# Will this change to a Trainium2 kernel pass its check?

The kernel runs 3 model parts in a row (loftr, citri, dsdec) on the 8 cores of one Trainium2 chip. It is written with Tile and Bass and kept as a source tree under src/, which a build step joins into one file. The check builds it, runs it in the instruction-level simulator with the race detector on, and compares the outputs with a reference. The source before the change passes.

## The change

~~~diff
--- a/src/common/exchange.py
+++ b/src/common/exchange.py
@@ -7,6 +7,12 @@
             cc.wait_inc(recv, inc, acquire=[dst])
         return cc.last_trigger
 GATHER = dict(repeat="R p f -> S p R f")
+def probe(k, i, sem, value):
+    pool = k.nc.gpsimd
+    for arm in pool.switch_core_id(n=CHIP_ARMS):
+        pool.wait_ge(sem, value)
+        pool.remote_sem_update(remote_sem=getattr(k.pair, f"dbg{i}"), local_sem=k.sent.dbg, **target(arm, arm.logical % 8 ^ 1))
+    pool.wait_ge(getattr(k.pair, f"dbg{i}"), 16)
 def to_partner(k, ready, dst, src, there, credit=None, more=None):
     pool = k.nc.gpsimd
     for arm in pool.switch_core_id(n=CHIP_ARMS):
--- a/src/common/kernel.py
+++ b/src/common/kernel.py
@@ -19,7 +19,7 @@
         self.ring = [tc.alloc_semaphore(f"ring{i}") for i in range(RING)]
         self.go = tc.alloc_semaphore("go")
         self.small, self.fin, self.mark = sems("small", SMALL), sems("fin", SECTIONS), sems("mark", MARKS)
-        self.far, self.sent, self.own = sems("far", ROWS, fresh=True), sems("sent", ROWS + " pair"), sems("own", "y0 y1")
-        self.pair = sems("pair", "credit h3 parts", fresh=True)
+        self.far, self.sent, self.own = sems("far", ROWS, fresh=True), sems("sent", ROWS + " pair dbg"), sems("own", "y0 y1")
+        self.pair = sems("pair", "credit h3 parts dbg0 dbg1 dbg2 dbg3 dbg4", fresh=True)
         self.y1 = tc.nc.dram_tensor("y1_every", [1024, 1024], BF)
 
--- a/src/schedule.py
+++ b/src/schedule.py
@@ -3,7 +3,7 @@
 from src.citri import norm as norm2
 from src.citri import out as out2
 from src.citri import plan as plan2
-from src.common import consts, rows, stream
+from src.common import consts, exchange, rows, stream
 from src.common.kernel import START
 from src.common.sections import close, section, solo
 from src.dsdec import cache, context, final, latent, scores, vectors, weights
@@ -68,17 +68,22 @@
         wo, up, rest = load.weights(k, "w_o", "w_mup", "w_mdown")
         stream.run(k, plan1.WO, [wo, load3.cache(k, 0), *stream.pieces(up), load3.cache(k, 1), *stream.pieces(rest)])
         n = load2.taps(k, n)
-        n = conv.diagonals(k, n, range(8))
-        n = down.begin(k, n)
+        pool = n
         n = state.total(k, n)
+        exchange.probe(k, 0, k.pe, n.pe)
         n = query.mix(k, n)
         n = o = oproj.run(k, n)
+        exchange.probe(k, 1, k.pe, n.pe)
+        n2 = conv.diagonals(k, pool, range(8))
+        n2 = down.begin(k, n2)
+        n = n._replace(pool=n2.pool)
         late = []
         def more(n):
             late.extend((n.pe, ((0, 7, n.act - 1, 0),)))
             return cache.turned(k, n, 1, late[1])
         n = mlp.norm(k, n, *between(k, 0, (3, 4, 0, 0)), more)
         n = mlp.up(k, n)
+        exchange.probe(k, 2, k.pe, n.pe)
         n = cache.copied(k, n, 1, late[1], late[0], alone=True)
         vectors.vectors(k)
         n = vectors.turn(k, n)
@@ -87,11 +92,13 @@
         stream.run(k, plan2.WDOWN, load2.second(k, o.pe))
         stream.run(k, plan3.WUK, [load3.keys(k), *load3.queries(k)])
         down.bias(k)
+        exchange.probe(k, 3, k.pe, n.pe)
         n, ready = conv.edges(k, n)
         n = load2.columns(k, vectors.columns(k, n, 2), 3)
         n = conv.run(k, n, ready)
         c = n.pe
         n = norm2.bias(k, vectors.blank(k, n))
+        exchange.probe(k, 4, k.pe, c)
         k.nc.gpsimd.nop().then_inc(k.mark.begun, 1)
         pe, one, two = [], ((4, 6, n.act + 5, 0),), []
         def fill(i, n):
~~~

## Review

The change adds five probes on the Pool queue between partner cores and moves conv.diagonals and down.begin after oproj.run. The order of the moved pieces is set in src/schedule.py. Which steps stand around the moved lines?

~~~text
$ cat -n src/schedule.py | sed -n '1,80p'
1	from src.citri import conv, down, gate, pair, up
2	from src.citri import load as load2
3	from src.citri import norm as norm2
4	from src.citri import out as out2
5	from src.citri import plan as plan2
6	from src.common import consts, rows, stream
7	from src.common.kernel import START
8	from src.common.sections import close, section, solo
9	from src.dsdec import cache, context, final, latent, scores, vectors, weights
10	from src.dsdec import down as down3
11	from src.dsdec import load as load3
12	from src.dsdec import mlp as mlp3
13	from src.dsdec import oproj as oproj3
14	from src.dsdec import plan as plan3
15	from src.dsdec import query as query3
16	from src.loftr import kv, load, mlp, norm, oproj, out, query, state
17	from src.loftr import plan as plan1
18	def first(k):
19	    with section(k, "state", "01234567", plan1.STATE, ("state", 4, "ssend")):
20	        load.start(k)
21	        n = consts.fixed(k, START)
22	        n = kv.counts(k, state.blank(k, n))
23	        k.nc.tensor.wait_ge(k.dve, 1)
24	        consts.warm(k, 3, 38)
25	        n = g = norm.gains(k, n)
26	        consts.warm(k, 3, 8)
27	        n = s = norm.stats(k, n, 0)
28	        n = r = norm.rows(k, n, 0, s.act)
29	        consts.warm(k, 3, 24)
30	        n, ready = norm.blocks(k, n, 0, r.pe, g.act)
31	        n = s = norm.stats(k, n, 1)
32	        n = p = kv.first(k, n, 0, ready)
33	        n = u = norm.rows(k, n, 1, s.act)
34	        n = m = kv.low(k, n, 0, p.pe)
35	        n, ready = norm.blocks(k, n, 1, u.pe, g.act)
36	        n = e = kv.power(k, n, 0, m.dve)
37	        k.nc.tensor.wait_ge(k.pool, 3)
38	        n = p = kv.second(k, n, 0, ready)
39	        n = m = kv.low(k, n, 1, p.pe)
40	        n = kv.keys(k, n, 0, e.act)
41	        n = p = kv.first(k, n, 1)
42	        n = e = kv.power(k, n, 1, m.dve)
43	        n = kv.values(k, n, 0, p.pe)
44	        n = p = kv.second(k, n, 1)
45	        f = n
46	        n = kv.keys(k, n, 1, e.act)
47	        n = kv.values(k, n, 1, p.pe)
48	        consts.warm(k, 5, 4)
49	        kv.state(k, f, 0, k.mark.state)
50	        n = kv.state(k, n, 1, k.mark.state)
51	        n = query.project(k, n)
52	        n = load.columns(k, n)
53	        n = oproj.begin(k, n)
54	        n = consts.means(k, n)
55	        close(k, n, "state")
56	    return n
57	def between(k, b, bank):
58	    before = []
59	    def wait(n):
60	        before.append(n.pe)
61	        return cache.turned(k, n, b, (bank,))
62	    return wait, lambda n: cache.copied(k, n, b, (bank,), before[0], alone=True)
63	def second(k, n):
64	    a = k.a
65	    with section(k, "dense", "4567", plan1.DENSE + plan2.DENSE, ("begun", 1, "h3 y0r"), ("norm3", 1, "wup", "0123")):
66	        k.nc.sync.wait_ge(k.dve, n.dve)
67	        n = mlp.bias(k, n)
68	        wo, up, rest = load.weights(k, "w_o", "w_mup", "w_mdown")
69	        stream.run(k, plan1.WO, [wo, load3.cache(k, 0), *stream.pieces(up), load3.cache(k, 1), *stream.pieces(rest)])
70	        n = load2.taps(k, n)
71	        n = conv.diagonals(k, n, range(8))
72	        n = down.begin(k, n)
73	        n = state.total(k, n)
74	        n = query.mix(k, n)
75	        n = o = oproj.run(k, n)
76	        late = []
77	        def more(n):
78	            late.extend((n.pe, ((0, 7, n.act - 1, 0),)))
79	            return cache.turned(k, n, 1, late[1])
80	        n = mlp.norm(k, n, *between(k, 0, (3, 4, 0, 0)), more)
~~~

The change extends src/common/exchange.py by probe. How do the existing exchanges use remote_sem_update, target, sent and wait_ge?

~~~text
$ cat -n src/common/exchange.py | sed -n '1,21p'
1	from src.common.cores import CHIP_ARMS, engines, target
2	EVERY = [list(range(8))]
3	def broadcast(tc, *moves):
4	    with tc.collective(replica_groups=EVERY, shared_outs=[dst for dst, _, _ in moves], sems=len(moves)) as cc:
5	        incs = [cc.remote_dma_broadcast_einops(dst, src, remote_sem=recv, **pattern) for (dst, src, pattern), recv in zip(moves, cc.sems)]
6	        for (dst, _, _), recv, inc in zip(moves, cc.sems, incs):
7	            cc.wait_inc(recv, inc, acquire=[dst])
8	        return cc.last_trigger
9	GATHER = dict(repeat="R p f -> S p R f")
10	def to_partner(k, ready, dst, src, there, credit=None, more=None):
11	    pool = k.nc.gpsimd
12	    for arm in pool.switch_core_id(n=CHIP_ARMS):
13	        other = target(arm, arm.logical % 8 ^ 1)
14	        assert engines(arm, arm.logical % 8 ^ 1) == 16
15	        for sem, value in ready:
16	            pool.wait_ge(sem, value)
17	        pool.remote_dma(dst, src, remote_sem=there, local_sem=k.sent.pair, **other)
18	        if credit:
19	            pool.remote_sem_update(remote_sem=credit, local_sem=k.sent.pair, **other)
20	        if more:
21	            more(arm)
~~~

These lines showed k.sent.pair in src/common/exchange.py lines 10 to 21, and the order in src/schedule.py lines 65 to 80. Hazards opened: Pool counts after the move, shared sent.dbg, Pool blocking on a partner. Which engine, counts and tiles does src/citri/conv.py use?

~~~text
$ cat -n src/citri/conv.py | sed -n '1,42p'
1	from src.citri.config import CONV_N, FIRST, ORDER, OWN_IN, OWN_OUT, TAPS
2	from src.common.ops import OP, spread
3	from src.common.gemm import product
4	BANKS = (0, 1, 7)
5	def diagonals(k, n, blocks):
6	    k.nc.gpsimd.wait_ge(k.act, n.act)
7	    for b in blocks:
8	        taps = k.a.vc2[:, 0:88].rearrange("p (j b) -> p j b", b=8)[:, :, b]
9	        k.nc.gpsimd.affine_select(out=k.a.diag[:, b], in_=spread(taps, 2, 128), compare_op=OP.is_equal, fill=0.0, base=0,
10	                                  pattern=[[0, TAPS], [-1, 128]], channel_multiplier=1).then_inc(k.pool, 1)
11	    return n._replace(pool=n.pool + len(blocks))
12	def edges(k, n):
13	    nc, a = k.nc, k.a
14	    early, late = (128, 6, 2), (122, 6, 3)
15	    for engine, sem, h, (first, m, e) in ((nc.gpsimd, k.pool, 0, early), (nc.gpsimd, k.pool, 0, late), (nc.vector, k.dve, 1, early), (nc.gpsimd, k.pool, 1, late)):
16	        cols = a.y0c[:, 2 * h:2 * h + 2, first:first + m]
17	        engine.wait_ge(*((k.act, n.act) if h else (k.dve, n.dve)))
18	        engine.tensor_scalar(cols, cols, a.edge[:, e:e + 1], None, OP.mult).then_inc(sem, 1)
19	    at = 0
20	    for first, m in OWN_IN:
21	        nc.gpsimd.tensor_copy(a.y0o[:, :, at:at + m], a.y0c[:, :, first:first + m]).then_inc(k.pool, 1)
22	        at += m
23	    ready = (((k.pool, n.pool + 2),), ((k.pool, n.pool + 3), (k.dve, n.dve + 1)))
24	    return n._replace(dve=n.dve + 1, pool=n.pool + 5), ready
25	def run(k, n, ready):
26	    nc, a = k.nc, k.a
27	    for s, b in enumerate(ORDER):
28	        for sem, value in ready[s // 4] if s % 4 == 0 else ():
29	            nc.tensor.wait_ge(sem, value)
30	        out = a.f32(BANKS[s // 3])[:, (s % 3) * CONV_N:(s % 3 + 1) * CONV_N]
31	        ins = product(k, out, ((a.diag[:, b, j, :], a.y0c[:, b % 4, FIRST + j:FIRST + j + CONV_N]) for j in range(TAPS)))
32	        if s in (2, 5, 7):
33	            ins.then_inc(k.pe, 1)
34	            n = n._replace(pe=n.pe + 1)
35	    return n
36	def parts(a, i):
37	    out, at, m = [], 0, (3, 3, 2)[i]
38	    bank = a.f32(BANKS[i])[:, 0:m * CONV_N].rearrange("p (b c) -> p b c", b=m)
39	    for first, n in OWN_OUT:
40	        out.append((bank[:, :, first:first + n], slice(3 * i, 3 * i + m), slice(at, at + n), m))
41	        at += n
42	    return out
~~~

The file showed conv.diagonals on gpsimd waiting for k.act, writing a.diag from a.vc2 with eight k.pool increments, and conv.edges counting from n.pool at lines 23 and 24. Which Pool work, semaphores and tiles does down.begin use?

~~~text
$ cat -n src/citri/down.py | sed -n '1,78p'
1	from src.citri.config import NEXT, SUM, VEC
2	from src.citri.pair import HALF
3	from src.citri.plan import WDOWN
4	from src.common import stream
5	from src.common.gemm import block, product
6	from src.common.ops import AF, OP
7	W, BANK = 14, 5
8	def begin(k, n):
9	    a = k.a
10	    k.nc.gpsimd.memset(a.pat[:, 0:6], 1.0).then_inc(k.pool, 1)
11	    k.nc.gpsimd.memset(a.pat[:, 6:7], 128.0).then_inc(k.pool, 1)
12	    k.nc.gpsimd.memset(a.pat[:, 7:14], 0.0).then_inc(k.pool, 1)
13	    return n._replace(pool=n.pool + 3)
14	def bias(k):
15	    k.nc.sync.dma_start(out=k.a.brow[0:1, 0:2, :].rearrange("o i c -> o (i c)"), in_=k.ins["citri_b_down0"].rearrange("(o c) -> o c", o=1)).then_inc(k.small.bdown, 16)
16	def rows(k, n, act):
17	    nc, a = k.nc, k.a
18	    out = [a.f32(BANK)[:, o * W:o * W + W] for o in range(8)]
19	    def piece(i):
20	        nc.tensor.wait_ge(k.act, act + i + 1)
21	        for o in range(8):
22	            ins = nc.tensor.matmul(out[o], block(a.wdown, i, o), a.hid2[:, i, :, NEXT.start:SUM + 1:2], start=False, stop=i == 7, skip_group_check=True)
23	        return ins
24	    def between(o):
25	        if o == 0:
26	            stream.wait(nc.tensor, k, WDOWN)
27	            nc.tensor.wait_ge(k.small.bdown, 16)
28	            nc.tensor.wait_ge(k.act, act)
29	            for i in range(8):
30	                nc.tensor.matmul(out[i], a.brow[:, i // 4, i % 4 * 128:i % 4 * 128 + 128], a.pat[:], start=i == 0, stop=False, skip_group_check=True)
31	        elif o > 1:
32	            piece(o - 2)
33	        if o == 7:
34	            piece(6)
35	            piece(7).then_inc(k.pe, 1)
36	    return between
37	def partial(k, n, blocks, act):
38	    nc, a = k.nc, k.a
39	    for i, o in enumerate(blocks):
40	        out = a.f32(o % 4)[:, 0:128]
41	        if o >= 4:
42	            nc.tensor.wait_ge(k.act, act + o - 3)
43	        product(k, out, ((block(a.wdown, i, o), a.hid2[:, i, 1, 0:128]) for i in range(8))).then_inc(k.pe, 1)
44	        at = VEC["b_down"] + o
45	        bias = a.vc2[:, at:at + 1]
46	        (nc.scalar if o < 5 else nc.vector).wait_ge(k.pe, n.pe + i + 1)
47	        if o < 5:
48	            nc.scalar.activation(out=a.psend[:, o, :], in_=out, func=AF.Identity, bias=bias).then_inc(k.act, 1)
49	        else:
50	            nc.vector.tensor_scalar(a.psend[:, o, :], out, bias, None, OP.add).then_inc(k.dve, 1)
51	    late = sum(o >= 5 for o in blocks)
52	    return n._replace(pe=n.pe + len(blocks), act=n.act + len(blocks) - late, dve=n.dve + late)
53	def own(k, n, blocks):
54	    for o in blocks:
55	        ins = product(k, k.a.f32(6 + o // 4)[:, o % 4 * 128:o % 4 * 128 + 128], ((block(k.a.wdown, i, o), k.a.hid2[:, i, 0, 0:128]) for i in range(8)))
56	        if o % 4 == 3:
57	            ins.then_inc(k.pe, 1)
58	            n = n._replace(pe=n.pe + 1)
59	    return n
60	def scaled(k, n, pe):
61	    for o in range(8):
62	        k.nc.scalar.wait_ge(k.pe, pe - 1 + o // 4)
63	        k.nc.scalar.mul(k.a.yT[:, o, :], k.a.f32(6 + o // 4)[:, o % 4 * 128:o % 4 * 128 + 128], k.a.gl[:, 2, o:o + 1]).then_inc(k.act, 1)
64	    return n._replace(act=n.act + 8)
65	def received(k, n):
66	    a = k.a
67	    k.nc.vector.wait_ge(k.pair.parts, HALF)
68	    for o in range(8):
69	        k.nc.vector.scalar_tensor_tensor(a.y1T[:, o, :], a.precv[:, o, :], a.gl[:, 2, o:o + 1], a.y0o[:, o % 4, :], OP.mult, OP.add).then_inc(k.dve, 1)
70	    return n._replace(dve=n.dve + 8)
71	def gated(k, n, act):
72	    nc, a = k.nc, k.a
73	    nc.vector.wait_ge(k.act, act)
74	    nc.vector.wait_ge(k.dve, n.dve)
75	    for h in range(2):
76	        s = slice(4 * h, 4 * h + 4)
77	        nc.vector.tensor_tensor(a.y1T[:, s, :], a.y1T[:, s, :], a.yT[:, s, :], OP.add).then_inc(k.dve, 1)
78	    return n._replace(dve=n.dve + 2)
~~~

down.begin writes a.pat by three Pool memsets with k.pool increments and no wait of its own. The Pool total must stay right between the old and new places. Where over src/ do gpsimd, k.pool and n.pool stand?

~~~text
$ grep -rnE 'gpsimd|k\.pool|\.pool\b|pool=' src
src/citri/down.py:10:    k.nc.gpsimd.memset(a.pat[:, 0:6], 1.0).then_inc(k.pool, 1)
src/citri/down.py:11:    k.nc.gpsimd.memset(a.pat[:, 6:7], 128.0).then_inc(k.pool, 1)
src/citri/down.py:12:    k.nc.gpsimd.memset(a.pat[:, 7:14], 0.0).then_inc(k.pool, 1)
src/citri/down.py:13:    return n._replace(pool=n.pool + 3)
src/citri/gate.py:11:    nc.gpsimd.wait_ge(k.pool, n.pool)
src/citri/gate.py:12:    nc.gpsimd.tensor_copy(a.e2s[:, X].rearrange("p (b c) -> p b c", b=4), a.y0o[:, :, NEXT]).then_inc(mark, 1)
src/citri/conv.py:6:    k.nc.gpsimd.wait_ge(k.act, n.act)
src/citri/conv.py:9:        k.nc.gpsimd.affine_select(out=k.a.diag[:, b], in_=spread(taps, 2, 128), compare_op=OP.is_equal, fill=0.0, base=0,
src/citri/conv.py:10:                                  pattern=[[0, TAPS], [-1, 128]], channel_multiplier=1).then_inc(k.pool, 1)
src/citri/conv.py:11:    return n._replace(pool=n.pool + len(blocks))
src/citri/conv.py:15:    for engine, sem, h, (first, m, e) in ((nc.gpsimd, k.pool, 0, early), (nc.gpsimd, k.pool, 0, late), (nc.vector, k.dve, 1, early), (nc.gpsimd, k.pool, 1, late)):
src/citri/conv.py:21:        nc.gpsimd.tensor_copy(a.y0o[:, :, at:at + m], a.y0c[:, :, first:first + m]).then_inc(k.pool, 1)
src/citri/conv.py:23:    ready = (((k.pool, n.pool + 2),), ((k.pool, n.pool + 3), (k.dve, n.dve + 1)))
src/citri/conv.py:24:    return n._replace(dve=n.dve + 1, pool=n.pool + 5), ready
src/citri/pair.py:7:        k.nc.gpsimd.nop().then_inc(k.mark.pair, 1)
src/citri/pair.py:12:        k.nc.gpsimd.nop().then_inc(k.mark.parts, 1)
src/schedule.py:37:        k.nc.tensor.wait_ge(k.pool, 3)
src/schedule.py:95:        k.nc.gpsimd.nop().then_inc(k.mark.begun, 1)
src/schedule.py:222:        k.nc.gpsimd.nop().then_inc(k.mark.rows1, 1)
src/schedule.py:251:        k.nc.gpsimd.wait_ge(k.sent.pair, 48)
src/common/sections.py:8:    for engine, sem, count in ((k.nc.tensor, k.pe, n.pe), (k.nc.scalar, k.act, n.act), (k.nc.vector, k.dve, n.dve), (k.nc.gpsimd, k.pool, n.pool)):
src/common/stream.py:22:    k.nc.gpsimd.nop().then_inc(k.go, 1)
src/common/rows.py:4:    pool, rank = k.nc.gpsimd, arm.logical % 8
src/common/rows.py:12:    for arm in k.nc.gpsimd.switch_core_id(n=CHIP_ARMS):
src/common/rows.py:16:            k.nc.gpsimd.wait_ge(sem, engines(arm) * count)
src/common/consts.py:14:    nc.gpsimd.memset(a.ident[:], 0.0).then_inc(k.pool, 1)
src/common/consts.py:15:    nc.gpsimd.wait_ge(k.pool, n.pool + 1)
src/common/consts.py:16:    nc.gpsimd.affine_select(out=a.ident[:], in_=a.ident[:], compare_op=OP.not_equal, fill=1.0, base=0, pattern=[[-1, 128]], channel_multiplier=1).then_inc(k.pool, 1)
src/common/consts.py:17:    nc.gpsimd.memset(a.hT[:, :, NP:], 0.0).then_inc(k.pool, 1)
src/common/consts.py:18:    return n._replace(dve=n.dve + 8, pool=n.pool + 3)
src/common/exchange.py:11:    pool = k.nc.gpsimd
src/common/kernel.py:18:        self.pe, self.act, self.dve, self.pool = (tc.alloc_semaphore(f"at_{n}") for n in Counts._fields)
src/loftr/norm.py:8:    k.nc.tensor.wait_ge(k.pool, 2)
src/loftr/kv.py:24:    k.nc.gpsimd.wait_ge(k.small.edge, 16)
src/loftr/kv.py:26:        k.nc.gpsimd.tensor_copy(k.a.vv[:, t, 0:groups, 64:65], k.a.edge[:, t:t + 1].unsqueeze(1).broadcast_to([128, groups, 1])).then_inc(k.pool, 1)
src/loftr/kv.py:27:    return n._replace(pool=n.pool + 2)
src/loftr/kv.py:56:    for sem, value in ((k.dve, n.dve), (k.act, n.act), (k.pool, n.pool)):
src/loftr/state.py:5:    k.nc.gpsimd.memset(k.a.sn[:], 0.0).then_inc(k.pool, 1)
src/loftr/state.py:6:    k.nc.gpsimd.memset(k.a.sd[:], 0.0).then_inc(k.pool, 1)
src/loftr/state.py:7:    return n._replace(pool=n.pool + 2)
(52 lines in all)
~~~

The output gave 40 of 52 lines, with stream.py line 22 and src/schedule.py lines 95, 222 and 251 among the Pool users; src/dsdec was missing. Where in src/dsdec does Pool work or a k.pool count stand?

~~~text
$ grep -rnE 'gpsimd|k\.pool|\.pool\b|pool=|n\.pool' src/dsdec
src/dsdec/final.py:5:    k.nc.gpsimd.memset(k.a.fall[:], 0.0).then_inc(k.pool, 1)
src/dsdec/final.py:6:    return n._replace(pool=n.pool + 1)
src/dsdec/vectors.py:14:    nc.gpsimd.memset(a.turn[:], 0.0).then_inc(k.pool, 1)
src/dsdec/vectors.py:16:        nc.gpsimd.wait_ge(k.pool, n.pool + i + 1)
src/dsdec/vectors.py:17:        nc.gpsimd.affine_select(out=a.turn[:], in_=a.turn[:], compare_op=OP.not_equal, fill=fill, base=base, pattern=[[1, 64]],
src/dsdec/vectors.py:18:                                channel_multiplier=-1).then_inc(k.pool, 1)
src/dsdec/vectors.py:22:    nc.vector.wait_ge(k.pool, n.pool + 3)
src/dsdec/vectors.py:26:    return n._replace(dve=n.dve + 3, pool=n.pool + 3)
src/dsdec/vectors.py:30:        k.nc.gpsimd.memset(t, 0.0).then_inc(k.pool, 1)
src/dsdec/vectors.py:36:    return n._replace(dve=n.dve + 7, pool=n.pool + 2)
src/dsdec/vectors.py:38:    k.nc.gpsimd.memset(w[:, :, 352:384], 0.0).then_inc(k.pool, 1)
src/dsdec/vectors.py:39:    return n._replace(pool=n.pool + 1)
~~~

The two Pool lists add up to the 52 lines and show no Pool line in src/loftr/query.py, src/loftr/oproj.py or src/loftr/mlp.py. The earlier output of 40 lines ended in src/loftr/state.py at line 7. Which engines does state.total use, and does it take n.pool?

~~~text
$ cat -n src/loftr/state.py | sed -n '1,21p'
1	from src.common import exchange
2	from src.common.ops import AF
3	from src.common.gemm import product
4	def blank(k, n):
5	    k.nc.gpsimd.memset(k.a.sn[:], 0.0).then_inc(k.pool, 1)
6	    k.nc.gpsimd.memset(k.a.sd[:], 0.0).then_inc(k.pool, 1)
7	    return n._replace(pool=n.pool + 2)
8	def gather(k):
9	    exchange.broadcast(k.tc, (k.a.sall[:], k.a.ssend[:].rearrange("p g c -> p (g c)"), exchange.GATHER))
10	def total(k, n):
11	    nc, a = k.nc, k.a
12	    out = a.f32(0)[:, 0:260]
13	    product(k, out, ((a.ident[:], a.sall[:, r, :]) for r in range(8))).then_inc(k.pe, 1)
14	    p = out.rearrange("p (g c) -> p g c", g=4)
15	    nc.scalar.wait_ge(k.pe, n.pe + 1)
16	    nc.vector.wait_ge(k.pe, n.pe + 1)
17	    nc.scalar.activation(out=a.sd[0:64, :, 0:64], in_=p[0:64, :, 64:65].broadcast_to([64, 4, 64]), func=AF.Copy).then_inc(k.act, 1)
18	    nc.vector.tensor_copy(a.sd[64:128, :, 64:128], p[64:128, :, 0:1].broadcast_to([64, 4, 64])).then_inc(k.dve, 1)
19	    nc.scalar.activation(out=a.sn[0:64, :, 0:64], in_=p[0:64, :, 0:64], func=AF.Copy).then_inc(k.act, 1)
20	    nc.vector.tensor_copy(a.sn[64:128, :, 64:128], p[64:128, :, 1:65]).then_inc(k.dve, 1)
21	    return n._replace(pe=n.pe + 1, act=n.act + 2, dve=n.dve + 2)
~~~

state.total uses PE, scalar and vector. Next the users of the pair and sent semaphores decide whether partner waits can block. Where over src/ do k.pair, k.sent, to_partner and vc2 stand?

~~~text
$ grep -rnE 'k\.pair|k\.sent|to_partner|mark\.begun|a\.vc2|a\.diag|latT\[|wo3|a\.pat\b' src
src/citri/down.py:10:    k.nc.gpsimd.memset(a.pat[:, 0:6], 1.0).then_inc(k.pool, 1)
src/citri/down.py:11:    k.nc.gpsimd.memset(a.pat[:, 6:7], 128.0).then_inc(k.pool, 1)
src/citri/down.py:12:    k.nc.gpsimd.memset(a.pat[:, 7:14], 0.0).then_inc(k.pool, 1)
src/citri/down.py:30:                nc.tensor.matmul(out[i], a.brow[:, i // 4, i % 4 * 128:i % 4 * 128 + 128], a.pat[:], start=i == 0, stop=False, skip_group_check=True)
src/citri/down.py:45:        bias = a.vc2[:, at:at + 1]
src/citri/down.py:67:    k.nc.vector.wait_ge(k.pair.parts, HALF)
src/citri/norm.py:24:    return norms.scale(k, n, act, a.c2, a.rs3[:], a.h3, 128, a.vc2, [VEC["g_a"] + b for b in ORDER])
src/citri/norm.py:27:    bias = k.a.vc2[:, VEC["b_a"]:VEC["b_a"] + 8].rearrange("p (h q) -> p q h", h=2)
src/citri/gate.py:33:    nc.scalar.activation(out=a.sqb[:], in_=a.sq[:, 0:1], func=AF.Relu, scale=1 / 1024, bias=a.vc2[:, VEC["b_sq"]:VEC["b_sq"] + 1]).then_inc(k.act, 1)
src/citri/gate.py:45:    nc.vector.tensor_tensor(a.gl[:, 1, :], a.f32(4)[:, 0:8], a.vc2[:, VEC["b_ex"]:VEC["b_ex"] + 8], OP.add).then_inc(k.dve, 1)
src/citri/conv.py:8:        taps = k.a.vc2[:, 0:88].rearrange("p (j b) -> p j b", b=8)[:, :, b]
src/citri/conv.py:9:        k.nc.gpsimd.affine_select(out=k.a.diag[:, b], in_=spread(taps, 2, 128), compare_op=OP.is_equal, fill=0.0, base=0,
src/citri/conv.py:31:        ins = product(k, out, ((a.diag[:, b, j, :], a.y0c[:, b % 4, FIRST + j:FIRST + j + CONV_N]) for j in range(TAPS)))
src/citri/up.py:11:        nc.tensor.wait_ge(k.pair.h3, HALF)
src/citri/up.py:21:            nc.vector.tensor_tensor(a.gb2[:, o:o + 1], out[:, 128:129], a.vc2[:, at:at + 1], OP.add).then_inc(k.dve, 1)
src/citri/load.py:15:    return consts.turn(k, n, k.a.vr2, 88, 7, k.a.vc2[:, 0:88])
src/citri/load.py:18:    n = consts.turn(k, n, k.a.vr2b, 49, bank, k.a.vc2[:, 88:137])
src/citri/load.py:20:    k.nc.scalar.mul(k.a.gl[:, 0, :], k.a.vc2[:, 129:137], 0.5).then_inc(k.act, 1)
src/citri/pair.py:6:        exchange.to_partner(k, ((k.mark.h3, 1),), k.a.h3p[:], k.a.h3[:], k.pair.h3, k.pair.credit, more)
src/citri/pair.py:7:        k.nc.gpsimd.nop().then_inc(k.mark.pair, 1)
src/citri/pair.py:11:        exchange.to_partner(k, ((k.pair.credit, HALF), (k.act, n.act), (k.dve, n.dve)), k.a.precv[:], k.a.psend[:], k.pair.parts)
src/schedule.py:95:        k.nc.gpsimd.nop().then_inc(k.mark.begun, 1)
src/schedule.py:204:    pair.norm(k, lambda arm: rows.arm_sends(k, arm, out.places(k), k.far.y0, k.sent.y0, ((k.mark.y0r, 1),)), *out.every(k), a.y0r[:])
src/schedule.py:221:        rows.send(k, (out2.places(k, k.y1), k.far.y1, k.sent.y1, ((k.mark.y1r, 1),)))
src/schedule.py:251:        k.nc.gpsimd.wait_ge(k.sent.pair, 48)
src/common/arena.py:57:DIAGB = [*((f"latT{b}", [128, 4, 512], BF) for b in range(3, 6)), ("wo3", [128, 16, 256], BF)]
src/common/exchange.py:10:def to_partner(k, ready, dst, src, there, credit=None, more=None):
src/common/exchange.py:17:        pool.remote_dma(dst, src, remote_sem=there, local_sem=k.sent.pair, **other)
src/common/exchange.py:19:            pool.remote_sem_update(remote_sem=credit, local_sem=k.sent.pair, **other)
src/dsdec/final.py:9:    rows.send(k, (places, k.far.fs, k.sent.fs, ((k.dve, n.dve),)), ends=((k.sent.y0, 3), (k.sent.y1, 2), (k.sent.fs, 1)))
src/dsdec/plan.py:7:    "wuv3 wo3 wgate wupg fall "
src/dsdec/plan.py:10:    "ones5 wo3 mixall "
src/dsdec/cache.py:27:            copy(k.a.latT[first + i][:, 2 * h:2 * h + 2, :].rearrange("p c s -> p (c s)"), k.a.bf(pair[h])).then_inc(sem, 1)
src/dsdec/scores.py:18:            keys = a.latT[b][:, c, :] if c < 4 else a.rotT[:, b, :]
src/dsdec/load.py:19:    return [*(values(k, b) for b in range(1, 4)), (k.a.wo3[:], k.ins["dsdec_w_o"].rearrange("(b p) c -> p b c", p=128), ()), *stream.pieces(columns_of(k, k.a.wgate, "gate")), *stream.pieces(columns_of(k, k.a.wupg, "up"))]
src/dsdec/oproj.py:10:        ins = product(k, a.f32(4)[:, i * 48:i * 48 + 48], ((block(a.wo3, h, i), a.mixall[:, :, h * 6:h * 6 + 6]) for h in range(16)))
~~~

That list shows sent.pair awaited at 48 in schedule.py line 251; no line shows a wait on sent.dbg. Which Pool exchanges and waits follow at the end of src/schedule.py, around line 251?

~~~text
$ cat -n src/schedule.py | sed -n '190,256p'
190	        n = c = weights.turn(k, n, 1, f.dve)
191	        n = context.context(k, n, 0, (2, 3), ())
192	        n = context.context(k, n, 1, range(4), ((k.dve, c.dve),))
193	        consts.warm(k, 7, 4)
194	        n = context.copies(k, n, n.pe)
195	        n = context.mix(k, n, k.mark.mixs)
196	        consts.warm(k, 3, 24)
197	        close(k, n, "attend")
198	    return n
199	def run(k):
200	    a = k.a
201	    n = first(k)
202	    state.gather(k)
203	    n, *two = second(k, n)
204	    pair.norm(k, lambda arm: rows.arm_sends(k, arm, out.places(k), k.far.y0, k.sent.y0, ((k.mark.y0r, 1),)), *out.every(k), a.y0r[:])
205	    stream.release(k)
206	    with solo(k, "keep0", *out.every(k), a.y0r[:]):
207	        rows.keep(k, out.places(k), k.own.y0, (k.mark.y0r, 1))
208	        k.nc.sync.nop().then_inc(k.mark.keep0, 1)
209	    k.tc.no_sync_barrier()
210	    n = half(k, n, *two)
211	    gate.gather(k)
212	    stream.release(k)
213	    pair.parts(k, n)
214	    with solo(k, "y0", *out.every(k)):
215	        rows.landed(k, out.every(k), k.far.y0, 3, (k.own.y0, 48), k.mark.y0)
216	    rows.store(k, out.stores(k))
217	    n = third(k, n)
218	    query3.scatter(k)
219	    stream.release(k)
220	    with solo(k, "rows1", k.y1[:, :], a.y1r[:]):
221	        rows.send(k, (out2.places(k, k.y1), k.far.y1, k.sent.y1, ((k.mark.y1r, 1),)))
222	        k.nc.gpsimd.nop().then_inc(k.mark.rows1, 1)
223	    k.tc.no_sync_barrier()
224	    n = fourth(k, n)
225	    with solo(k, "keep1", k.y1[:, :], a.y1r[:]):
226	        rows.keep(k, out2.places(k, k.y1), k.own.y1, (k.mark.y1r, 1))
227	        k.nc.sync.nop().then_inc(k.mark.keep1, 1)
228	    k.tc.no_sync_barrier()
229	    oproj3.gather_mix(k)
230	    with section(k, "project", "34", plan3.PROJECT, ("os", 1, "os")):
231	        n = oproj3.oproj(k, n, k.mark.os)
232	        consts.warm(k, 3, 32)
233	        close(k, n, "project")
234	    oproj3.gather_o(k)
235	    stream.release(k)
236	    with section(k, "mlp", "2356", plan3.MLP, ("hid3", 1, "hid3")):
237	        stream.behind(k, 4)
238	        stream.run(k, plan3.WDOWN, load3.sixth(k))
239	        consts.warm(k, 6, 16)
240	        n = mlp3.norm(k, n)
241	        n = mlp3.gate(k, n, k.mark.hid3)
242	        consts.warm(k, 6, 24)
243	        close(k, n, "mlp")
244	    with solo(k, "y1", k.y1[:, :]):
245	        rows.landed(k, [k.y1[:, :]], k.far.y1, 2, (k.own.y1, 32), k.mark.y1)
246	    sent = mlp3.gather_hidden(k)
247	    rows.store(k, [(k.outs[1][:, :], k.y1[:, :])], sent, max_dma_last_dim=512)
248	    with section(k, "final", "01234", plan3.FINAL, *((f"out{q}", 1, f"y2r{q}") for q in range(4))):
249	        n = d = down3.down(k, n)
250	        final.send(k, d)
251	        k.nc.gpsimd.wait_ge(k.sent.pair, 48)
252	        consts.warm(k, 1, 30)
253	        n = final.total(k, n)
254	        close(k, n, "final")
255	    for q in range(4):
256	        k.nc.scalar.dma_start(out=k.outs[2][:, q * 512:q * 512 + 512], in_=k.a.y2r[q][:])
~~~

Line 251 awaits sent.pair on Pool, while sent.dbg has no wait. The simulator may hold a rule on sends left open. What does lib/concourse/bass_interp.py check at the end of a run for semaphores and remote sends?

~~~text
$ grep -rnE 'still in flight|in flight at|never waited|not waited|unwaited|at kernel end|end of (the )?(kernel|program)|kernel.s end|check_outstanding' lib/concourse
(library or docs, not printed)
~~~

The list pointed to bass_interp.py lines 5491 on for outstanding DMAs at the end of a run. What makes the simulator's end check raise?

~~~text
$ cat -n lib/concourse/bass_interp.py | sed -n '5470,5535p'
(library or docs, not printed)
~~~

What does the check of the changed kernel report?

## Verdict

1. The change moves conv.diagonals and down.begin behind oproj.run and adds five probes, each sending to the partner with local_sem sent.dbg and waiting on its own dbg semaphore for 16.
2. Pool counts: the two grep lists (52 lines) show no Pool work in state.total, query.mix or oproj.run, so n2.pool is the old total of pool plus 11. conv.run waits for the Pool count of conv.edges, behind diag. Closed.
3. Deadlock: each probe waits for a PE count whose Pool inputs stand ahead on the queue, and the partner runs the same program. Likely closed; not every wait of mlp was read.
4. Heaviest: line 251 and final.py line 9 await sent.pair, y0, y1 and fs, but sent.dbg has no wait. The missing wait likely shows as a semaphore race.

Forecast: semaphore race.

## The check

~~~text
tile_stack_loftr_citri_dsdec.py: 49 modules, 1755 lines
E   concourse.bass_interp.WorkerRaceCondition: Worker process crashed during simulation: 1 (exit code 1), 2 (exit code 1), 3 (exit code 1), 4 (exit code 1), 5 (exit code 1), 6 (exit code 1), 7 (exit code 1), 8 (exit code 1)
E   Worker 1 raised bass_rust.SemaphoreRace: Pool (I-8677) clears semaphore 164:sent_dbg from 80 to 0 but is not ordered after these increments of it, which may then land after it:
E     Pool (I-632) (incremented it to 16)
E     Pool (I-1064) (incremented it to 32)
E     Pool (I-1623) (incremented it to 48)
E     Pool (I-2114) (incremented it to 64)
E     Pool (I-2624) (incremented it to 80)
E   (The other workers' errors are in this exception's `raised`, and on stderr.)
1 failed
~~~

## Finding the cause

The result confirmed a semaphore race: Pool clears sent_dbg from 80 to 0 with five unordered increments, 16 apart. The final section awaits sent.pair at 48, and the patch adds the like wait on sent.dbg. Does the kernel pass once Pool waits for 80 there?

The message names Pool (I-8677) on worker 1, core 0, clearing sent_dbg from 80 to 0 while five Pool instructions, which raised it to 16, 32, 48, 64 and 80, are not ordered before the clear. Each is the remote_sem_update in exchange.probe, called five times in src/schedule.py with local_sem=k.sent.dbg. The wait that ends probe is on the core's own dbg semaphore, which the partner's send raises; it does not prove that the core's own send has completed. The original source awaits sent.pair at 48 on Pool in the final section, but the change, which added dbg to the sent list in src/common/kernel.py, added no wait on it. Thus the local increments may land after the clear.

~~~diff
--- a/src/schedule.py
+++ b/src/schedule.py
@@ -256,6 +256,7 @@
         n = d = down3.down(k, n)
         final.send(k, d)
         k.nc.gpsimd.wait_ge(k.sent.pair, 48)
+        k.nc.gpsimd.wait_ge(k.sent.dbg, 80)
         consts.warm(k, 1, 30)
         n = final.total(k, n)
         close(k, n, "final")
~~~

The kernel likely passes. Five sends raise sent.dbg by 16 each, so 80 is reached only when every send has completed, and Pool orders the later clear behind its wait. The sends precede the final section by far, so no stop is expected.

~~~text
tile_stack_loftr_citri_dsdec.py: 49 modules, 1756 lines
Relative error of output 0 in the simulator: 2.717e-03
Relative error of output 1 in the simulator: 4.004e-03
Relative error of output 2 in the simulator: 4.572e-03
1 passed
~~~

## Why

In src/common/exchange.py, probe sends remote_sem_update with local_sem=k.sent.dbg; src/schedule.py calls it five times, and the change added no wait on that semaphore. The wait that ends probe is on the core's own dbg semaphore, a different one from sent.dbg. On worker 1, which is core 0, SemaphoreRace reported that Pool clears sent_dbg from 80 to 0 without being ordered after the five increments to 16, 32, 48, 64 and 80. Adding Pool's wait for sent.dbg at 80 beside the wait for sent.pair at 48 was the sole edit, and the check then passed, with the moved conv.diagonals and down.begin and all five probes still in place. To carry away: the sources that passed had a Pool wait for the full count of each local semaphore named in exchange.py's sends, and the one that failed lacked it for sent.dbg.

Read before the verdict: src/schedule.py:1-80, src/common/exchange.py:1-21, src/citri/conv.py:1-42, src/citri/down.py:1-78, src/loftr/state.py:1-21, src/schedule.py:190-256, lib/concourse/bass_interp.py:5470-5535.
